# Will this change to a Trainium2 kernel pass its check?

The kernel runs 4 model parts in a row (deberta, fastc, griffin, zamba) on the 8 cores of one Trainium2 chip. It is written with Tile and Bass and kept as a source tree under src/, which a build step joins into one file. The check builds it, runs it in the instruction-level simulator with the race detector on, and compares the outputs with a reference. The source before the change passes.

## The change

~~~diff
--- a/src/common/vectors.py
+++ b/src/common/vectors.py
@@ -5,9 +5,12 @@
     return [Span(f"{prefix}_{name}", 2 * n, first, last) for name, n in sizes.items()]
 def spread(k, name, row, bank):
     n = row.shape[1]
-    ps, tile = k.ps(bank, [128, -(-n // 512) * 512], F32), k.sb(name, [ROWS, n])
-    add_row(k, ps[:ROWS, :n], row, start=True, stop=True)
-    k.nc.scalar.copy(out=tile[:], in_=ps[:ROWS, :n])
+    tile = k.sb(name, [ROWS, n])
+    for lo in range(0, n, 512):
+        hi = min(n, lo + 512)
+        ps = k.ps(bank, [128, 512], F32)
+        add_row(k, ps[:ROWS, : hi - lo], row[:, lo:hi], start=True, stop=True)
+        k.nc.scalar.copy(out=tile[:, lo:hi], in_=ps[:ROWS, : hi - lo])
 def lay(k, prefix, groups, queue):
     n = next(iter(groups[0].values())).shape[0]
     tile = k.sb(f"{prefix}_rows1", [128, max(len(g) for g in groups), n])
--- a/src/deberta/inputs.py
+++ b/src/deberta/inputs.py
@@ -1,8 +1,8 @@
 from concourse import bass
-from src.common import vectors
+from src.common import vectors, warm
 from src.common.arena import Banks
 from src.common.bundle import Bundle
-from src.common.kit import ALU, BF, ds
+from src.common.kit import BF, ds
 from src.deberta.config import D, FF, HPC, KD, OWN, POS, Q, TOKENS
 from src.deberta.plan import BAND, GAINS, ROWS, columns
 def bias_band(k, queue, band):
@@ -35,17 +35,16 @@
     nc, xs = k.nc, k["d_x"]
     xT, xq = k.sb("d_xT", [128, KD, TOKENS]), k.sb("d_xq", [128, KD, Q])
     banks = Banks(k, [4, 5, 6, 7])
+    warm.keep(k, 3, 12)
     for f in range(KD):
         ps = banks.take([128, TOKENS], BF)
         for a in range(KD):
             nc.tensor.transpose(ps[:, a * 128 : (a + 1) * 128], xs[:, a, f * 128 : (f + 1) * 128], k["ident"][:])
+        warm.keep(k, 3, 2)
         if f % 2:
             nc.scalar.copy(out=xT[:, f, :], in_=ps[:])
         else:
             nc.vector.tensor_copy(out=xT[:, f, :], in_=ps[:])
         nc.vector.tensor_copy(out=xq[:, f, ::-1], in_=xT[:, f, ds(k.rank("vector") % 2 * Q, Q)])
     k["d_cols_"].build(k, 0)
-    band = k["d_bias"]
-    for h in range(HPC):
-        nc.vector.tensor_scalar(out=band[:, h, :], in0=band[:, h, :], scalar1=-1.0, scalar2=None, op0=ALU.mult)
 
--- a/src/deberta/output.py
+++ b/src/deberta/output.py
@@ -1,13 +1,10 @@
-from src.common import norms, vectors
+from src.common import norms
 from src.common.arena import Banks
 from src.common.kit import ALU, F32, ds
 from src.common.vectors import add_row
-from src.deberta.plan import GAINS
 from src.deberta.config import D, EPS, KD, OWN
 def run(k):
     nc, w = k.nc, k.stream.get("d_wo")
-    for name in GAINS:
-        vectors.spread(k, "d_" + name, k["d_" + name], 2)
     own = k.sb("d_mixo", [128, 2, 4, OWN])
     halves = k["d_mixr"][:].rearrange("p h (g u) t -> p h g (u t)", u=2)
     for h in range(2):
--- a/src/deberta/qkv.py
+++ b/src/deberta/qkv.py
@@ -1,7 +1,9 @@
+from src.common import vectors
 from src.common.arena import Banks
 from src.common.kit import ALU, F32
 from src.common.matmul import accumulate
 from src.deberta.config import HPC, KD, Q, TOKENS, WID
+from src.deberta.plan import GAINS
 PARTS = ((0, 128), (128, 64))
 def keys(k, i, lo, ps):
     (at, n), w = PARTS[i], k.stream.get("d_qkv")
@@ -23,9 +25,13 @@
     for lo in (0, Q):
         keys(k, 0, lo, banks.take([128, Q], F32))
     queries(k, 0, banks.take([128, Q], F32))
+    band = k["d_bias"]
+    for h in range(HPC):
+        k.nc.vector.tensor_scalar(out=band[:, h, :], in0=band[:, h, :], scalar1=-1.0, scalar2=None, op0=ALU.mult)
 def rest(k, bank):
     k.sb("d_va", [128, 6, WID])
     def on_bank(f, *args):
         return lambda: f(k, *args, k.ps(bank, [128, Q], F32))
-    return [on_bank(values, t) for t in range(6)] + [on_bank(keys, 1, lo) for lo in (0, Q)] + [on_bank(queries, 1)]
+    gains = [lambda name=name: vectors.spread(k, "d_" + name, k["d_" + name], bank) for name in GAINS]
+    return [on_bank(values, t) for t in range(6)] + [on_bank(keys, 1, lo) for lo in (0, Q)] + [on_bank(queries, 1)] + gains
 
~~~

## Review

No result has been printed yet; the change moves the gain spreads from src/deberta/output.py into src/deberta/qkv.py, the negation of d_bias into qkv.py, and adds warm.keep in inputs.py. Which lines of src define or call warm.keep, spread, rest, d_bias and the gain tiles?

~~~text
$ grep -rnE 'warm|spread\(|qkv\.|d_bias|GAINS|def keep|_rows1' src
src/griffin/inproj.py:1:from src.common import norms, warm
src/griffin/inproj.py:25:    warm.keep(k, 3, 16)
src/griffin/mlp.py:22:        rb = rb or rms.spread(k, "g", 7, ss8, D, EPS)
src/deberta/output.py:5:from src.deberta.plan import GAINS
src/deberta/output.py:9:    for name in GAINS:
src/deberta/output.py:10:        vectors.spread(k, "d_" + name, k["d_" + name], 2)
src/deberta/inputs.py:7:from src.deberta.plan import BAND, GAINS, ROWS, columns
src/deberta/inputs.py:26:    bias_band(k, second, k.sb("d_bias", [128, HPC, BAND]))
src/deberta/inputs.py:30:    vectors.lay(k, "d", [{n: ins["deberta_" + v] for n, v in group.items()} for group in (ROWS, GAINS)], third)
src/deberta/inputs.py:48:    band = k["d_bias"]
src/deberta/plan.py:6:GAINS = {"ga": "g_a", "gm": "g_m", "bm": "b_m"}
src/deberta/plan.py:14:        Span("d_va", 6 * WID * 2, "d.qkv", "d.attn"), Span("d_bias", HPC * BAND * 2, "d.in", "d.attn"), Span("d_bup", FF // 3 * 2, "d.in", "d.mlp"),
src/deberta/plan.py:20:    out += vectors.spans("d", {n: D for n in GAINS} | {"rows1": len(ROWS) * D}, "d.in", "d.end")
src/deberta/attention.py:1:from src.common import softmax, warm
src/deberta/attention.py:9:    jobs = qkv.rest(k, 6)
src/deberta/attention.py:24:        bias = k["d_bias"][:, h, qt * softmax.QT : qt * softmax.QT + TOKENS]
src/deberta/attention.py:32:    warm.keep(k, 3, 10)
src/schedule.py:2:from src.common import consts, export, mlp, warm
src/schedule.py:45:    d_qkv.first(k)
src/schedule.py:54:    f_qkv.expect(k)
src/schedule.py:56:    f_qkv.run(k)
src/schedule.py:118:        spans = consts.spans(STAGES[0], STAGES[-1]) + warm.spans(STAGES[0], STAGES[-1]) + mlp.spans("d.mlp", "f.ffn2") + d_plan.spans() + f_plan.spans() + g_plan.spans() + z_plan.spans()
src/schedule.py:124:        warm.build(k)
src/common/warm.py:8:def keep(k, bank, count):
src/common/rms.py:16:def spread(k, prefix, bank, every, count, eps):
src/common/vectors.py:6:def spread(k, name, row, bank):
src/common/vectors.py:13:    tile = k.sb(f"{prefix}_rows1", [128, max(len(g) for g in groups), n])
src/common/norms.py:1:from src.common import warm
src/common/norms.py:14:    warm.keep(k, WARM_BANK, WARM)
src/fastc/inputs.py:5:from src.fastc.plan import GAINS, ROWS, columns
src/fastc/inputs.py:13:    vectors.lay(k, "f", [{n: ins["fastc_" + v] for n, v in group.items()} for group in (ROWS, GAINS)], small)
src/fastc/inputs.py:38:    for name in GAINS:
src/fastc/inputs.py:39:        vectors.spread(k, "f_" + name, k["f_" + name], 7)
src/fastc/plan.py:6:GAINS = {"gout": "g_out", "bout": "b_out"}
src/fastc/plan.py:24:    out += vectors.spans("f", {n: D for n in GAINS} | {"rows1": len(ROWS) * D}, "d.in", "f.end")
src/fastc/attention.py:1:from src.common import softmax, warm
src/fastc/attention.py:29:    warm.keep(k, 3, 8)
src/fastc/qkv.py:1:from src.common import norms, warm
src/fastc/qkv.py:49:    warm.keep(k, 3, 18)
src/zamba/output.py:22:    nc, rb = k.nc, rms.spread(k, "zo", 7, k["zo_ss8"], INNER, EPS)
(41 lines in all)
~~~

The grep listed the callers: src/deberta/attention.py line 9 takes qkv.rest on bank 6, line 32 warms bank 3, and src/deberta/plan.py lines 14 and 20 place d_bias and the gains. How does attention.py consume the jobs and which banks does it hold?

~~~text
$ cat -n src/deberta/attention.py | sed -n '1,70p'
1	from src.common import softmax, warm
2	from src.common.arena import Banks
3	from src.common.kit import ALU, BF, F32
4	from src.deberta import qkv
5	from src.deberta.config import HPC, OWN, Q, TOKENS
6	PER_HEAD = Q // softmax.QT
7	def run(k):
8	    mx, out = Banks(k, [7]), k.sb("d_mix", [128, 2, 2, Q])
9	    jobs = qkv.rest(k, 6)
10	    k.nc.vector.memset(out[64:128, 1], 0.0)
11	    k.open(k.sb("d_mixr", [128, 2, 8, OWN])[:])
12	    sums = {}
13	    def mix(h, pT):
14	        at = 64 * (h % 2)
15	        ps = sums[h // 2] = sums.get(h // 2) or mx.take([128, Q], F32)
16	        softmax.mix(k, ps[at : at + 64], lambda kt: k["d_va"][:, kt, h * 64 : h * 64 + 64], pT)
17	        if h > 0:
18	            n = 128 if h == 1 else 64
19	            bias = k["d_cols_"].at(f"bv{h // 2}")[:n]
20	            k.nc.vector.tensor_scalar(out=out[:n, h // 2, 0, ::-1], in0=ps[:n], scalar1=bias, scalar2=None, op0=ALU.add)
21	            k.nc.scalar.add(out=out[:n, h // 2, 1, ::-1], in_=ps[:n], add=bias)
22	    def unit(h, qt, pT):
23	        at, tile = slice(64 * (h % 2), 64 * (h % 2) + 64), slice(qt * softmax.QT, (qt + 1) * softmax.QT)
24	        bias = k["d_bias"][:, h, qt * softmax.QT : qt * softmax.QT + TOKENS]
25	        then = (lambda: mix(h, pT)) if qt == PER_HEAD - 1 else None
26	        return softmax.Unit(lambda: k[f"d_q{h // 2}"][at, tile], lambda: k[f"d_k{h // 2}"][at], bias, pT, qt, (h + qt) % 2 == 1, then)
27	    turned = [k.sb("sm_pT", [128, softmax.KT, Q], BF) for _ in range(2)]
28	    units = [unit(h, qt, turned[h % 2]) for h in range(HPC) for qt in range(PER_HEAD)]
29	    softmax.run(k, units, Banks(k, [0, 2], 2), Banks(k, [4, 5]), jobs, 2)
30	    k.window.post(0, out[:].rearrange("p h u q -> p h (u q)"), rearrange="R p h (S t) -> S p h R t")
31	    k.stream.advance("d.out", k["d_mixr"][0:1, 0, 0, 0:16])
32	    warm.keep(k, 3, 10)
~~~

Those lines show the jobs going to softmax.run at line 29 with last argument 2, alongside banks 0 and 2 (size 2), 4, 5 and 7. Does softmax.run drain the complete job list and how many jobs per unit does it take?

~~~text
$ cat -n src/common/softmax.py | sed -n '1,80p'
1	from concourse import mybir
2	from src.common.arena import Span
3	from src.common.kit import AF, ALU, BF, F32
4	KEYS, KT, QT = 768, 6, 128
5	HUGE = 3.0e38
6	def spans(first, last, queries):
7	    return [
8	        Span("sm_s", KEYS * 4, first, last, copies=3),
9	        Span("sm_p", KEYS * 2, first, last, copies=3),
10	        Span("sm_max", 4, first, last, copies=4), Span("sm_sum", 4, first, last, copies=4),
11	        Span("sm_pT", KT * queries * 2, first, last, copies=2),
12	    ]
13	class Unit:
14	    def __init__(self, q, key, bias, pT, qt, on_act, then=None):
15	        self.q, self.key, self.bias, self.pT, self.qt, self.on_act, self.then = q, key, bias, pT, qt, on_act, then
16	def run(k, units, sc, tr, jobs=(), per_step=0):
17	    n, jobs = len(units), list(jobs)
18	    raw, p = {}, {}
19	    for i in range(-1, n + 2):
20	        if i + 1 < n:
21	            raw[i + 1] = scores(k, sc, units[i + 1])
22	        if 0 <= i < n:
23	            p[i] = weigh(k, raw.pop(i), units[i].bias)
24	        if 0 <= i - 1 < n:
25	            scale(k, *p[i - 1])
26	        if 0 <= i - 2 < n:
27	            turn(k, tr, p.pop(i - 2)[0], units[i - 2])
28	            if units[i - 2].then:
29	                units[i - 2].then()
30	        for job in jobs[:per_step]:
31	            job()
32	        del jobs[:per_step]
33	def scores(k, banks, u):
34	    ps, q, key = banks.take([128, 1024], F32), u.q(), u.key()
35	    for lo, hi in ((0, 512), (512, KEYS)):
36	        k.nc.tensor.matmul(ps[:, lo:hi], lhsT=q, rhs=key[:, lo:hi], start=True, stop=True)
37	    return ps[:, :KEYS]
38	def weigh(k, s, bias):
39	    top, p, total = k.sb("sm_max", [128, 1], F32), k.sb("sm_p", [128, KEYS], BF), k.sb("sm_sum", [128, 1], F32)
40	    if bias is None:
41	        k.nc.vector.reduce_max(out=top[:], in_=s, axis=mybir.AxisListType.X, negate=True)
42	    else:
43	        raw, s = s, k.sb("sm_s", [128, KEYS], F32)[:]
44	        k.nc.vector.tensor_tensor_reduce(out=s, in0=raw, in1=bias, scale=1.0, scalar=HUGE, op0=ALU.add, op1=ALU.min, accum_out=top[:])
45	    k.nc.scalar.activation(out=p[:], in_=s, func=AF.Exp, bias=top[:], scale=1.0 if bias is None else -1.0, accum_out=total[:])
46	    return p, total
47	def scale(k, p, total):
48	    k.nc.vector.reciprocal(out=total[:], in_=total[:])
49	    k.nc.gpsimd.tensor_scalar(out=p[:], in0=p[:], scalar1=total[:], scalar2=1.0, op0=ALU.mult, op1=ALU.mult)
50	def turn(k, banks, p, u):
51	    ps = banks.take([128, KT, QT], BF)
52	    for kt in range(KT):
53	        k.nc.tensor.transpose(ps[:, kt, :], p[:, kt * 128 : (kt + 1) * 128], k["ident"][:])
54	    dst = u.pT[:, :, u.qt * QT : (u.qt + 1) * QT]
55	    if u.on_act:
56	        k.nc.scalar.copy(out=dst, in_=ps[:])
57	    else:
58	        k.nc.vector.tensor_copy(out=dst, in_=ps[:])
59	def mix(k, ps, values, pT):
60	    for kt in range(KT):
61	        k.nc.tensor.matmul(ps, lhsT=values(kt), rhs=pT[:, kt, :], start=kt == 0, stop=kt == KT - 1)
~~~

How do the helpers in src/common/vectors.py place rows and spread them?

~~~text
$ cat -n src/common/vectors.py | sed -n '1,70p'
1	from src.common.arena import Span
2	from src.common.kit import F32
3	ROWS = 96
4	def spans(prefix, sizes, first, last):
5	    return [Span(f"{prefix}_{name}", 2 * n, first, last) for name, n in sizes.items()]
6	def spread(k, name, row, bank):
7	    n = row.shape[1]
8	    ps, tile = k.ps(bank, [128, -(-n // 512) * 512], F32), k.sb(name, [ROWS, n])
9	    add_row(k, ps[:ROWS, :n], row, start=True, stop=True)
10	    k.nc.scalar.copy(out=tile[:], in_=ps[:ROWS, :n])
11	def lay(k, prefix, groups, queue):
12	    n = next(iter(groups[0].values())).shape[0]
13	    tile = k.sb(f"{prefix}_rows1", [128, max(len(g) for g in groups), n])
14	    for q, names in enumerate(groups):
15	        for i, (name, v) in enumerate(names.items()):
16	            k.t[f"{prefix}_{name}"] = row = tile[32 * q : 32 * q + 1, i, :]
17	            queue.dma_start(out=row, in_=v.unsqueeze(0))
18	def lay_long(k, name, v, per, queue):
19	    tile = k.sb(name, [128, per])
20	    for q in range(v.shape[0] // per):
21	        queue.dma_start(out=tile[32 * q : 32 * q + 1, :], in_=v[q * per : (q + 1) * per].unsqueeze(0))
22	    def piece(c):
23	        q, at = divmod(c * 512, per)
24	        return tile[32 * q : 32 * q + 1, at : at + 512]
25	    return piece
26	def add_row(k, ps, row, start=False, stop=False):
27	    n, width = ps.shape
28	    p = row.start_partition()
29	    for lo in range(0, width, 512):
30	        hi = min(width, lo + 512)
31	        k.nc.tensor.matmul(ps[:, lo:hi], lhsT=k["ones"][p : p + 1, :n], rhs=row[:, lo:hi], start=start, stop=stop)
~~~

softmax.py lines 30 to 32 run up to two jobs in each step of the range at line 19, after the turn, and vectors.py line 8 of spread opens one PSUM tile per call. How does src/common/arena.py place spans and rotate banks?

~~~text
$ cat -n src/common/arena.py | sed -n '1,80p'
1	from concourse import bass
2	SBUF_BYTES = 192 * 1024
3	BANK_BYTES = 2048
4	BANKS = 8
5	ALIGN = 32
6	class Span:
7	    def __init__(self, name, nbytes, first, last=None, copies=1):
8	        self.name, self.first, self.last, self.copies = name, first, last or first, copies
9	        self.nbytes = -(-nbytes // ALIGN) * ALIGN
10	def lay_out(spans, stages, base=0):
11	    at = {s: i for i, s in enumerate(stages)}
12	    named = {}
13	    for s in spans:
14	        one = named.setdefault(s.name, (s.nbytes, s.copies, []))
15	        assert one[:2] == (s.nbytes, s.copies) and at[s.first] <= at[s.last], s.name
16	        one[2].append((at[s.first], at[s.last]))
17	    placed, plan = [], {}
18	    def weight(item):
19	        _, (nbytes, copies, lives) = item
20	        return -sum(b - a for a, b in lives), -nbytes * copies
21	    for name, (nbytes, copies, lives) in sorted(named.items(), key=weight):
22	        size = nbytes * copies
23	        busy = sorted((o, o + n) for o, n, other in placed if any(x <= b and a <= y for a, b in lives for x, y in other))
24	        off = base
25	        for lo, hi in busy:
26	            if off + size <= lo:
27	                break
28	            off = max(off, hi)
29	        assert off + size <= SBUF_BYTES, f"{name}: {off + size} bytes of {SBUF_BYTES}"
30	        placed.append((off, size, lives))
31	        plan[name] = (off, nbytes, copies)
32	    return plan
33	class Arena:
34	    def __init__(self, tc, stack, spans, stages):
35	        self.plan = lay_out(spans, stages)
36	        self.turn = {}
37	        self.sbuf = stack.enter_context(tc.tile_pool(name="arena", bufs=1))
38	        self.psum = stack.enter_context(tc.tile_pool(name="banks", bufs=1, space=bass.MemoryType.PSUM))
39	    def sb(self, name, shape, dtype):
40	        off, nbytes, copies = self.plan[name]
41	        i = self.turn.get(name, 0)
42	        self.turn[name] = i + 1
43	        return self.sbuf.tile(shape, dtype, name=f"{name}_{i}", tag=f"{name}_{i}", offset=off + nbytes * (i % copies))
44	    def ps(self, bank, shape, dtype):
45	        i = self.turn["bank"] = self.turn.get("bank", 0) + 1
46	        return self.psum.tile(shape, dtype, name=f"ps{i}", tag=f"ps{i}", offset=bank * BANK_BYTES)
47	class Banks:
48	    def __init__(self, kit, banks, width=1):
49	        self.kit, self.banks, self.width, self.i = kit, banks, width, 0
50	    def take(self, shape, dtype):
51	        bank = self.banks[self.i % len(self.banks)]
52	        self.i += 1
53	        return self.kit.ps(bank, shape, dtype)
~~~

The change moves the negation out of lines 48 to 50 of src/deberta/inputs.py. How is d_bias filled, and which queue and engine does each load in this file use?

~~~text
$ cat -n src/deberta/inputs.py | sed -n '1,51p'
1	from concourse import bass
2	from src.common import vectors
3	from src.common.arena import Banks
4	from src.common.bundle import Bundle
5	from src.common.kit import ALU, BF, ds
6	from src.deberta.config import D, FF, HPC, KD, OWN, POS, Q, TOKENS
7	from src.deberta.plan import BAND, GAINS, ROWS, columns
8	def bias_band(k, queue, band):
9	    pos = k.ins["deberta_pos_bias"]
10	    first = POS - TOKENS - Q + 1 - k.rank("sync") % 2 * Q
11	    for h in range(HPC):
12	        src = bass.AP(tensor=pos.tensor, offset=first + POS * h, ap=[[1, 128], [1, BAND]])
13	        queue.dma_start(out=band[:, h, :], in_=src)
14	def load(k):
15	    nc, ins = k.nc, k.ins
16	    x = ins["deberta_x"]
17	    xs = k.sb("d_x", [128, KD, D])
18	    rows = x.rearrange("(a p) f -> p a f", p=128)
19	    for a in range(0, KD, 2):
20	        nc.sync.dma_start(out=xs[:, a : a + 2, :], in_=rows[:, a : a + 2, :])
21	    first, second, third = (Bundle(k, f"d_small{i}") for i in range(3))
22	    k.t["d_cols_"] = cols = columns(ins)
23	    cols.load(k, first)
24	    first.start()
25	    k.stream.advance("d.in", count=1)
26	    bias_band(k, second, k.sb("d_bias", [128, HPC, BAND]))
27	    second.start()
28	    own = k.sb("d_xown", [OWN, D])
29	    third.dma_start(out=own[:], in_=x[ds(k.rank("sync") * OWN, OWN), :])
30	    vectors.lay(k, "d", [{n: ins["deberta_" + v] for n, v in group.items()} for group in (ROWS, GAINS)], third)
31	    k.t["d_bups"] = vectors.lay_long(k, "d_bup", ins["deberta_b_up"], FF // 3, third)
32	    third.start()
33	    k.stream.advance("d.in")
34	def turn_x(k):
35	    nc, xs = k.nc, k["d_x"]
36	    xT, xq = k.sb("d_xT", [128, KD, TOKENS]), k.sb("d_xq", [128, KD, Q])
37	    banks = Banks(k, [4, 5, 6, 7])
38	    for f in range(KD):
39	        ps = banks.take([128, TOKENS], BF)
40	        for a in range(KD):
41	            nc.tensor.transpose(ps[:, a * 128 : (a + 1) * 128], xs[:, a, f * 128 : (f + 1) * 128], k["ident"][:])
42	        if f % 2:
43	            nc.scalar.copy(out=xT[:, f, :], in_=ps[:])
44	        else:
45	            nc.vector.tensor_copy(out=xT[:, f, :], in_=ps[:])
46	        nc.vector.tensor_copy(out=xq[:, f, ::-1], in_=xT[:, f, ds(k.rank("vector") % 2 * Q, Q)])
47	    k["d_cols_"].build(k, 0)
48	    band = k["d_bias"]
49	    for h in range(HPC):
50	        nc.vector.tensor_scalar(out=band[:, h, :], in0=band[:, h, :], scalar1=-1.0, scalar2=None, op0=ALU.mult)
~~~

Arena and plan lines place d_ga, d_gm, d_bm and d_rows1 over d.in to d.end, and d_bias over d.in to d.attn. Open hazards: order of warm.build, the loads behind Bundle, and bank 6 and bank 3 sharing. Where do lines 80 to 150 of schedule.py call warm.build and the constants?

~~~text
$ cat -n src/schedule.py | sed -n '80,150p'
80	        g_recurrent.scan(k, half, g_recurrent.gates(k, u[half]), *parts[half])
81	        k.idle(5)
82	    ahead = []
83	    for half in range(2):
84	        ahead.append(g_output.expect(k, half))
85	        g_output.project(k, half, ts[half])
86	        k.idle(4)
87	    export.store(k, 1, y1)
88	    got = g_mlp.expect(k, 0)
89	    g_mlp.down(k, g_mlp.hidden(k, *ahead[0]))
90	    return got, ahead[1]
91	def zamba(k, got, ahead):
92	    y2, y3 = export.columns(k, 2, 4, 128), export.columns(k, 3, 2, 256)
93	    z_inproj.expect(k)
94	    hid = g_mlp.hidden(k, *ahead)
95	    g_mlp.finish(k, 0, got)
96	    z_inproj.gather(k)
97	    rest = g_mlp.expect(k, 1)
98	    g_mlp.down(k, hid)
99	    z_inproj.norm_factor(k)
100	    k.idle(99)
101	    z_inproj.project(k)
102	    z_inproj.residual(k)
103	    z_inproj.convolution(k)
104	    z_output.expect(k, y2)
105	    z_ssd.run(k)
106	    z_output.squares(k)
107	    g_mlp.finish(k, 1, rest)
108	    z_output.project(k)
109	    k.window.deliver(g_mlp.rows(k)[:])
110	    export.store(k, 2, y2)
111	    k.open(root=y3)
112	    k.window.deliver(z_output.finish(k)[:]).close()
113	    export.store(k, 3, y3)
114	def run(tc, ins, outs):
115	    k = Kit(tc, ins, outs)
116	    k.add, k.ds = ALU.add, ds
117	    with ExitStack() as stack:
118	        spans = consts.spans(STAGES[0], STAGES[-1]) + warm.spans(STAGES[0], STAGES[-1]) + mlp.spans("d.mlp", "f.ffn2") + d_plan.spans() + f_plan.spans() + g_plan.spans() + z_plan.spans()
119	        loads = d_plan.loads(k.ins) + f_plan.loads(k.ins) + g_plan.loads(k.ins) + z_plan.loads(k)
120	        k.arena = Arena(tc, stack, spans + [load.span() for load in loads], STAGES)
121	        k.stream = Stream(k, loads)
122	        stack.enter_context(tc.manual_schedule())
123	        consts.build(k)
124	        warm.build(k)
125	        load_inputs(k)
126	        deberta(k)
127	        fastc(k)
128	        zamba(k, *griffin(k))
~~~

schedule.py lines 122 to 126 set manual_schedule and build the constants and warm before deberta. src/deberta/inputs.py line 26 puts the bias in the second and line 30 the gain rows in the third of the Bundles made at line 21. What does src/common/bundle.py do with their queues, semaphores and waits?

~~~text
$ cat -n src/common/bundle.py | sed -n '1,70p'
1	DMA_DONE = 16
2	class Bundle:
3	    def __init__(self, kit, name, queue=None):
4	        self.kit, self.name, self.queue, self.moves = kit, name, queue or kit.nc.sync, []
5	    def dma_start(self, *, out, in_):
6	        self.moves.append((out, in_))
7	    def start(self):
8	        tc = self.kit.tc
9	        sem = tc.alloc_semaphore(self.name)
10	        tiles = [self.kit.owner[n] for n in dict.fromkeys(out.tensor.name for out, _ in self.moves)]
11	        with tc.tile_critical(name=self.name, done={(sem, DMA_DONE * len(self.moves)): tiles}):
12	            for out, in_ in self.moves:
13	                self.queue.dma_start(out=out, in_=in_).then_inc(sem, DMA_DONE)
~~~

Bundle lines 8 to 13 give each bundle its own semaphore and hand its tiles a done count. attention.py line 5 and inputs.py line 6 import their widths from src/deberta/config.py. What are D, Q, TOKENS, HPC, FF, OWN and the stages there, so that the bank bytes of spread and the steps of softmax can be counted?

~~~text
$ grep -rnE = src/deberta/config.py
1:TOKENS, D, FF, HEADS, HD = 768, 768, 3072, 12, 64
2:OWN = 96
3:HPC = 3
4:WID = HPC * HD
5:Q = 384
6:KD, KF = D // 128, FF // 128
7:EPS = 1e-5
8:POS = 2 * TOKENS - 1
9:STAGES = ["d.in", "d.qkv", "d.attn", "d.out", "d.mlp", "d.end"]
10:FOUR = ("core_a", "core_b")
11:SPEC = {
~~~

The configuration gives deberta D 768, so chunks of 512 and 256 columns fill at most 2048 bytes of bank 6. The open question is how automatic dependencies and done semaphores order readers. Which docs lines describe manual_schedule, done= and overlapping tiles?

~~~text
$ grep -rnE 'manual_schedule|done=|start_partition|offset=' docs
(library or docs, not printed)
~~~

The docs grep pointed to docs/trainium-docs/programming-models/02-tile.md lines 48, 147 and 184. Which exact condition of line 48 lets the moved first write of d_ga and of bank 6 wait?

~~~text
$ cat -n docs/trainium-docs/programming-models/02-tile.md | sed -n '46,66p'
(library or docs, not printed)
~~~

The same grep pointed to docs/trainium-docs/programming-models/02-tile.md line 147 for done and line 184 for manual_schedule. Are the waits for a tile under done kept when its reader moves earlier on the same engine, and are values relative to the section's entry?

~~~text
$ cat -n docs/trainium-docs/programming-models/02-tile.md | sed -n '136,190p'
(library or docs, not printed)
~~~

The Tile page answers the question: an offset tile's first write waits for the last use of earlier tiles on its bytes, code behind a section that depends on how its body used a tile listed under done= is held until that tile's value is reached, those values count from section entry, and inside a manual_schedule region opened without engines= every engine issues in written order. No open cycle or lost wait was found; the body of start_partition was not shown. Does the changed kernel pass the check?

## Verdict

1. The change moves three gain spreads from output.py lines 9-10 to the end of qkv.rest, moves the d_bias negation to the end of qkv.first, splits spread into 512-column chunks and adds warm matmuls on bank 3.
2. SBUF: plan.py line 20 keeps gains and d_rows1 from d.in to d.end, line 14 keeps d_bias to d.attn; arena.py line 23 separates overlapping lives.
3. Banks: 512 F32 columns are 512 x 4 = 2048 bytes, one bank (arena.py line 3). Each chunk on bank 6 waits for the preceding tile's last use. Softmax takes banks 0-3, 4, 5 and mix bank 7. Warm's bank 3 has no reader in turn_x.
4. Jobs: 6 + 2 + 1 + 3 = 12, two per step, against 9 + 3 = 12 steps, so all drain.
5. Loads: bundle.py line 11 lists d_bias and d_rows1 under done, so the moved readers still wait; the bias reads of weigh (softmax.py line 44) follow the negation on vector.
6. Weightiest risk: PE waits for the scalar copy between chunks. That copy stands behind Exp work depending on earlier PE scores, so no cycle closes. Gain matmuls start at partition 32, but other bank 6 users are separated by reads.
7. start_partition on a nested slice is likely unchanged; old line 31 already sliced the row after taking it.

Forecast: passes.

## The check

~~~text
tile_stack_deberta_fastc_griffin_zamba.py: 50 modules, 1687 lines
Relative error of output 0 in the simulator: 3.490e-03
Relative error of output 1 in the simulator: 4.743e-03
Relative error of output 2 in the simulator: 7.249e-03
Relative error of output 3 in the simulator: 8.370e-03
1 passed
~~~

## What the pass rests on

The check passed, with output errors from 3.490e-03 to 8.370e-03. Softmax lines 27 to 32 run a mix before the jobs of its step, and attention.py line 15 keeps one bank 7 tile open for heads 0 and 1. Does the build refuse the gain spreads when they take bank 7 instead of bank 6?

The moved spreads rest on bank 6, where each tile is finished before the next job opens one. Bank 7 holds sums of heads 0 and 1 from the mix at step i = 4 (unit 2) to the mix at i = 7 (unit 5). Jobs 10 and 11, gm and bm, also run at i = 4, after that mix. On bank 7 their first PE write must wait for the last use of the sums tile, and head 1's PE matmuls into that tile stand later in the written order, so the wait closes a cycle.

~~~diff
--- a/src/deberta/qkv.py
+++ b/src/deberta/qkv.py
@@ -32,6 +32,6 @@
     k.sb("d_va", [128, 6, WID])
     def on_bank(f, *args):
         return lambda: f(k, *args, k.ps(bank, [128, Q], F32))
-    gains = [lambda name=name: vectors.spread(k, "d_" + name, k["d_" + name], bank) for name in GAINS]
+    gains = [lambda name=name: vectors.spread(k, "d_" + name, k["d_" + name], 7) for name in GAINS]
     return [on_bank(values, t) for t in range(6)] + [on_bank(keys, 1, lo) for lo in (0, Q)] + [on_bank(queries, 1)] + gains
 
~~~

A deadlock at the build is likely: Tile's scheduler should report a matmul of the gm spread, on vectors.py's add_row line, waiting for the release of the bank 7 sums tile held for the mix of head 1.

~~~text
tile_stack_deberta_fastc_griffin_zamba.py: 50 modules, 1687 lines
E   concourse.bass_interp.DeadlockException: Deadlock detected!
E   Tile ps39_638 (needed by I-639, InstMatmult from src/common/vectors.py:34) is waiting for a slot of tag 'ps39' (without tag= or offset=, a tile's tag is its name) of pool 'banks' (bufs=1); live tiles on the bytes of that tag's free slots: ps38_630.
E   If tiles on the same bytes must be live at the same time, give one of them other bytes, for example with offset= or a larger ring window.
Core 0 deadlocked waiting for tile slot ps39_638 (space=PSUM, bytes=262144, tag=Some("ps39_banks_100")) in I-639
(cores stuck: [0]; every core's waits and its program are in check.log)
1 failed
~~~

## Why

The moved spreads open their PSUM tiles on bank 6, where nc.scalar.copy reads each chunk before the next tile opens in written order. That kernel passed. Changing only the spreads' bank to 7 stopped the build: a matmul from src/common/vectors.py needed ps39 while ps38 was live on its bytes. By softmax.run's job order, ps38 is the sums tile of heads 0 and 1 and ps39 the first gm chunk, whose matmul is written before head 1's matmuls into ps38. The two runs isolate the bank; chunking, negation and warm matmuls were not isolated.

In these runs, the deberta gain spreads held where earlier tiles on their banks had their last use ahead of them in written order, and failed where one was still to be used.

Read before the verdict: src/deberta/attention.py:1-70, src/common/softmax.py:1-80, src/common/vectors.py:1-70, src/common/arena.py:1-80, src/deberta/inputs.py:1-51, src/schedule.py:80-150, src/common/bundle.py:1-70, docs/trainium-docs/programming-models/02-tile.md:46-66, docs/trainium-docs/programming-models/02-tile.md:136-190.
